# Will this change to a Trainium2 kernel pass its check?

The kernel runs 4 model parts in a row (eva02, gmlpl, whispd, pythia410) on the 8 cores of one Trainium2 chip. It is written with Tile and Bass and kept as a source tree under src/, which a build step joins into one file. The check builds it, runs it in the instruction-level simulator with the race detector on, and compares the outputs with a reference. The source before the change passes.

## The change

~~~diff
--- a/src/eva02/attention.py
+++ b/src/eva02/attention.py
@@ -6,8 +6,9 @@
 from src.eva02 import config as c
 HALF = c.TOKENS // 2
 class Pipeline:
-    def __init__(self, env, p, k, wave, warmers=0):
+    def __init__(self, env, p, k, wave, warmers=0, beside=None):
         self.env, self.nc, self.p, self.k, self.w = env, env.nc, p, k, p.w[wave]
+        self.beside = beside
         self.warmers = warmers
         self.units = [(slot, h) for slot in c.WAVES[wave] for h in range(c.HEADS)]
         self.n = len(self.units)
@@ -91,7 +92,7 @@
                 self.maximum(0)
                 self.exponential(0)
                 self.scores(1)
-                warm(self.env, self.s, self.k, 8)
+                self.beside(self.s) if self.beside else warm(self.env, self.s, self.k, 6)
             if r + 1 < self.n:
                 self.maximum(r + 1)
                 self.exponential(r + 1)
--- a/src/eva02/steps.py
+++ b/src/eva02/steps.py
@@ -7,7 +7,7 @@
 from src.eva02 import ffn, front, own
 def project(env, k, p):
     pairs, a = env.arena.pairs, env.arena
-    w, wb = p.w["a"], p.w["b"]
+    w = p.w["a"]
     with Section(env, "eva_front") as s:
         warm(env, s, k, 12)
         tabs = front.Tables(env, s, p, k)
@@ -18,31 +18,36 @@
         tabs.turn(ready)
         kr = front.Rotation(env, s, p, p.raw[:], p.kk[:], slice(0, c.TOKENS), a.pair(2, front.HALF), p.turnsin[0][:])
         qa = front.Rotation(env, s, p, w.raw[:], w.q[:], slice(0, 256), a.bank(3, 256), p.turnsin[1][:, :256])
-        qb = front.Rotation(env, s, p, wb.raw[:], wb.q[:], slice(256, 640), a.bank(1, 384), p.turnsin[0][:, :384])
         qa.swap(qraw, ready)
         kr.swap(raw, ready)
-        qbraw = front.queries(env, s, p, wb, 0, raw, None)
         kr.cosine(raw, tabs.done, on_pool=True)
         qa.cosine(qraw, tabs.done)
         qa.sine()
         kr.sine()
         qa.add()
         kr.add()
-        vdone = front.values(env, s, p, tabs.copied, ready)
-        qb.swap(qbraw)
-        qb.cosine(qbraw, tabs.done)
-        qb.sine(kr.done)
-        qb.add()
         s.keep(kr.done, p.raw, p.kk)
         s.keep(qa.done, w.raw, w.q)
-        s.keep(qb.done, wb.raw, wb.q)
-        s.keep(s.now("pe"), p.ht, p.wk, p.wq, p.wv, p.rot, k.ident)
-        s.keep(vdone, p.v, pairs[3], pairs[4])
-        s.keep([qb.read, qbraw], pairs[0])
+        s.keep(s.now("pe"), p.ht, p.wk, p.wq, p.rot, k.ident)
+        s.keep(raw, pairs[0])
         s.keep([qa.read, qraw], pairs[1])
         s.keep(kr.read, pairs[2])
-        s.keep(qb.done, *p.turnsin, p.cos, p.sin, p.cols.cols)
-        s.keep(vdone, p.cols.cols, p.bq8)
+        s.keep(tabs.copied, pairs[3])
+        s.keep(ready, pairs[3], pairs[4])
+        s.keep(s.now("dve"), *p.turnsin, p.cos, p.sin, p.cols.cols, p.rot, p.bq8)
+def late_projections(env, s, p, k, pipe):
+    a, wb = env.arena, p.w["b"]
+    vdone = front.values(env, s, p, None, None)
+    qbraw = front.queries(env, s, p, wb, 4, None, None)
+    qb = front.Rotation(env, s, p, wb.raw[:], wb.q[:], slice(256, 640), a.bank(5, 384), p.turnsin[0][:, :384])
+    qb.swap(qbraw)
+    qb.cosine(qbraw, None)
+    qb.sine()
+    qb.add()
+    pipe.mixed[-1], pipe.copied[-2], pipe.copied[-1], s.bank7 = vdone, qbraw, qb.read, vdone
+    s.keep(qb.done, wb.raw, wb.q, p.turnsin[0], p.cos, p.sin)
+    s.keep(s.now("pe"), p.ht, p.wq, p.wv, p.rot)
+    s.keep([vdone, qbraw], p.v, p.bq8)
 def columns(env, k, *sets):
     with Section(env, "columns") as s:
         free = None
--- a/src/schedule.py
+++ b/src/schedule.py
@@ -32,7 +32,8 @@
 TO_DRAM = "R (b a) d -> S b (R a) d"
 def program(env, k, stream, e, g, w, q):
     ea, eb, ga, gb = e.w["a"], e.w["b"], g.w["a"], g.w["b"]
-    pa, pb = Pipeline(env, e, k, "a", 2), Pipeline(env, e, k, "b", 2)
+    pb = Pipeline(env, e, k, "b", 2)
+    pa = Pipeline(env, e, k, "a", 2, lambda s: eva.late_projections(env, s, e, k, pa))
     e.cols2.clear(env)
     w.cols.clear(env)
     eload.first(env, e, stream)
@@ -40,13 +41,13 @@
     eload.second(env, e, stream)
     wload.source(env, w, stream)
     eva.project(env, k, e)
-    eva.columns(env, k, e.cols2, w.cols)
     Source(env, w, k, env.fill)
     eload.third(env, e, stream)
-    gload.weights(env, g, stream)
     with meet(env, "a", ea.land[:]) as m:
         eva.attend(env, pa)
         m.scatter(ea.part[:], a=16)
+    gload.weights(env, g, stream)
+    eva.columns(env, k, e.cols2, w.cols)
     k.select(env)
     with meet(env, "a", ea.rows[:]) as m:
         eva.attend(env, pb, 3)
~~~

## Review

The diff moves the value and second query projections into attend of wave a through a callback named beside. The first hunk edits the pipeline class: which waits do mixed and copied carry there?

~~~text
$ cat -n src/eva02/attention.py | sed -n '1,80p'
1	from concourse.mybir import AluOpType as Alu
2	from concourse.mybir import ActivationFunctionType as Act
3	from src.common.env import AX
4	from src.common.section import wait
5	from src.common.warm import warm
6	from src.eva02 import config as c
7	HALF = c.TOKENS // 2
8	class Pipeline:
9	    def __init__(self, env, p, k, wave, warmers=0):
10	        self.env, self.nc, self.p, self.k, self.w = env, env.nc, p, k, p.w[wave]
11	        self.warmers = warmers
12	        self.units = [(slot, h) for slot in c.WAVES[wave] for h in range(c.HEADS)]
13	        self.n = len(self.units)
14	        self.round, self.turn, self.pair_of = 0, 0, []
15	    def use(self, s):
16	        self.s = s
17	        self.scored, self.top, self.expd, self.normed, self.turned, self.copied, self.valued = ({} for _ in range(7))
18	        self.mixed, self.freed = {}, [None, None]
19	        return self
20	    def take(self):
21	        pair, self.turn = self.turn % 2, self.turn + 1
22	        return pair, self.freed[pair]
23	    def give(self, pair, tick):
24	        self.freed[pair] = tick
25	    def scores(self, u):
26	        slot, h = self.units[u]
27	        nc, p, rows = self.nc, self.p, slice(64 * h, 64 * h + 64)
28	        pair, free = self.take()
29	        self.pair_of.append(pair)
30	        ps = self.env.arena.pair(pair, HALF)
31	        wait(nc.tensor, free)
32	        for i in range(2):
33	            mm = nc.tensor.matmul(ps[:, i, :], lhsT=self.w.q[rows, u // 2 * 128:(u // 2 + 1) * 128], rhs=p.kk[rows, i * HALF:(i + 1) * HALF], start=True, stop=True)
34	        t = self.scored[u] = self.s.pe(mm)
35	        self.s.keep(t, self.w.q, p.kk, self.env.arena.pairs[pair])
36	    def maximum(self, u):
37	        nc, p, pair = self.nc, self.p, self.pair_of[u]
38	        wait(nc.vector, self.scored.get(u), self.expd.get(u - 2))
39	        t = self.top[u] = self.s.dve(nc.vector.tensor_reduce(out=p.neg[u % 2][:], in_=self.env.arena.pair(pair, HALF), axis=AX.XY, op=Alu.max, negate=True))
40	        self.s.keep(t, p.neg[u % 2], self.env.arena.pairs[pair])
41	    def exponential(self, u):
42	        nc, p, pair, i = self.nc, self.p, self.pair_of[u], u % 2
43	        wait(nc.scalar, self.top.get(u), self.turned.get(u - 2))
44	        t = self.expd[u] = self.s.act(nc.scalar.activation(out=p.p[i][:].rearrange("p (i n) -> p i n", i=2), in_=self.env.arena.pair(pair, HALF), func=Act.Exp, bias=p.neg[i][:], accum_out=p.sum[i][:]))
45	        self.give(pair, t)
46	        self.s.keep(t, p.neg[i], p.p[i], p.sum[i], self.env.arena.pairs[pair])
47	    def normalize(self, u):
48	        nc, p, i = self.nc, self.p, u % 2
49	        wait(nc.vector, self.expd.get(u))
50	        wait(nc.vector, self.s.dve(nc.vector.reciprocal(p.sum[i][:], p.sum[i][:])))
51	        t = self.normed[u] = self.s.dve(nc.vector.tensor_scalar(out=p.p[i][:], in0=p.p[i][:], scalar1=p.sum[i][:], scalar2=None, op0=Alu.mult))
52	        self.s.keep(t, p.p[i], p.sum[i])
53	    def transpose(self, u):
54	        nc, p = self.nc, self.p
55	        pt = self.env.arena.bank16(4 + u % 2, c.TOKENS)
56	        wait(nc.tensor, self.normed.get(u), self.copied.get(u - 2))
57	        for j in range(c.SLOTS):
58	            mm = nc.tensor.transpose(pt[:, j * 128:(j + 1) * 128], p.p[u % 2][:, j * 128:(j + 1) * 128], self.k.ident[:])
59	        t = self.turned[u] = self.s.pe(mm)
60	        self.s.keep(t, p.p[u % 2], self.k.ident, self.env.arena.pairs[2])
61	    def copy(self, u):
62	        nc, p, i = self.nc, self.p, u % 2
63	        pt = self.env.arena.bank16(4 + i, c.TOKENS)
64	        if u % 3 == 0 or self.env.fill.left:
65	            wait(nc.vector, self.turned.get(u), self.valued.get(u - 2))
66	            t = self.s.dve(nc.vector.tensor_copy(p.pt[i][:], pt))
67	        else:
68	            wait(nc.scalar, self.turned.get(u), self.valued.get(u - 2))
69	            t = self.s.act(nc.scalar.copy(p.pt[i][:], pt))
70	        self.copied[u] = t
71	        self.s.keep(t, p.pt[i], self.env.arena.pairs[2])
72	    def values(self, u):
73	        slot, h = self.units[u]
74	        nc, p, rows, w = self.nc, self.p, slice(64 * h, 64 * h + 64), self.w
75	        mix = self.env.arena.bank(6, 128)
76	        wait(nc.tensor, self.copied.get(u), self.mixed.get(u // 2 - 1))
77	        for j in range(c.SLOTS):
78	            mm = nc.tensor.matmul(mix[rows, :], lhsT=p.v[:, j, rows], rhs=p.pt[u % 2][:, j * 128:(j + 1) * 128], start=j == 0, stop=j == c.SLOTS - 1)
79	        t = self.valued[u] = self.s.pe(mm)
80	        self.s.keep(t, p.v, p.pt[u % 2], self.env.arena.pairs[3])
~~~

Lines 55, 56, 75 and 76 show bank 4 + u % 2 behind copied[u - 2] and bank 6 behind mixed[u // 2 - 1], so keys -2, -1 and -1 seed the first units. In what order do the stages of the attend body called in the diff and beside run, and who uses s.bank7?

~~~text
$ cat -n src/eva02/attention.py | sed -n '80,140p'
80	        self.s.keep(t, p.v, p.pt[u % 2], self.env.arena.pairs[3])
81	        if h == 1:
82	            i = u // 2
83	            wait(nc.scalar, t)
84	            t = self.mixed[i] = self.s.act(nc.scalar.activation(out=w.mixt[:, i * 128:(i + 1) * 128], in_=mix, func=Act.Identity, bias=p.cols("b_v")))
85	            self.s.keep(t, w.mixt, p.cols.cols, self.env.arena.pairs[3])
86	    def run(self, rounds):
87	        for _ in range(rounds):
88	            r, self.round = self.round, self.round + 1
89	            if r == 0:
90	                self.scores(0)
91	                self.maximum(0)
92	                self.exponential(0)
93	                self.scores(1)
94	                warm(self.env, self.s, self.k, 8)
95	            if r + 1 < self.n:
96	                self.maximum(r + 1)
97	                self.exponential(r + 1)
98	            if r + 2 < self.n:
99	                self.scores(r + 2)
100	            self.env.fill.put(self.s) or warm(self.env, self.s, self.k, self.warmers)
101	            if r < self.n:
102	                self.normalize(r)
103	                self.transpose(r)
104	            if 0 <= r - 1 < self.n:
105	                self.copy(r - 1)
106	                self.values(r - 1)
107	    def out(self, i):
108	        nc, p, w, s = self.nc, self.p, self.w, self.s
109	        pair, free = self.take()
110	        ps = self.env.arena.pair(pair)
111	        wait(nc.tensor, self.mixed.get(i), free)
112	        for h in range(2):
113	            mm = nc.tensor.matmul(ps[:, h, :], lhsT=w.mixt[:, i * 128:(i + 1) * 128], rhs=p.wo[:, h * 512:(h + 1) * 512], start=True, stop=True)
114	        t = s.pe(mm)
115	        wait(nc.vector, t)
116	        a = s.dve(nc.vector.tensor_copy(w.part[:, i, 0:512], ps[:, 0, :]))
117	        wait(nc.scalar, t)
118	        b = s.act(nc.scalar.copy(w.part[:, i, 512:1024], ps[:, 1, :]))
119	        self.give(pair, [a, b])
120	        s.keep(t, w.mixt, p.wo)
121	        s.keep([a, b], w.part, self.env.arena.pairs[pair])
122	    def finish(self):
123	        self.run(self.n + 1 - self.round)
124	        for i in range(self.w.n):
125	            self.out(i)
~~~

The same diff calls front.values, front.queries and front.Rotation from late_projections with banks 4 and 5 and waits of None. What do these functions wait on, which PSUM banks do they write, and what ticks do they return?

~~~text
$ cat -n src/eva02/front.py | sed -n '80,159p'
80	            wait(nc.scalar, turned[kt], tables.free)
81	            ready.append(s.act(nc.scalar.activation(out=p.ht[:, kt, :], in_=ps, func=Act.Identity, scale=g, bias=b)))
82	        else:
83	            wait(nc.vector, turned[kt])
84	            ready.append(s.dve(nc.vector.tensor_scalar(out=p.ht[:, kt, :], in0=ps, scalar1=g, scalar2=b, op0=Alu.mult, op1=Alu.add)))
85	    s.keep(turned[-1], *p.x, *p.xn)
86	    s.keep(ready, p.ga)
87	    return ready
88	def keys_queries(env, s, p, w, ready):
89	    nc, a = env.nc, env.arena
90	    ps, pq = a.pair(0, HALF), a.bank(2, w.n * 128)
91	    t0 = w.slots[0] * 128
92	    for kt in range(c.KT):
93	        wait(nc.tensor, ready[:3], ready[kt])
94	        for h in range(2):
95	            mm = nc.tensor.matmul(ps[:, h, :], lhsT=p.wk[:, kt, :], rhs=p.ht[:, kt, h * HALF:(h + 1) * HALF], start=kt == 0, stop=kt == c.KT - 1)
96	        if kt == c.KT - 1:
97	            t = s.pe(mm)
98	        mm = nc.tensor.matmul(pq, lhsT=p.wq[:, kt, :], rhs=p.ht[:, kt, t0:t0 + w.n * 128], start=kt == 0, stop=kt == c.KT - 1)
99	    wait(nc.scalar, t)
100	    raw = s.act(nc.scalar.activation(out=p.raw[:].rearrange("p (h n) -> p h n", h=2), in_=ps, func=Act.Identity, bias=p.cols("b_k")))
101	    wait(nc.vector, s.pe(mm))
102	    qraw = s.dve(nc.vector.tensor_scalar(out=w.raw[:], in0=pq, scalar1=p.cols("b_q"), scalar2=0.125, op0=Alu.add, op1=Alu.mult))
103	    return raw, qraw
104	class Rotation:
105	    def __init__(self, env, s, p, src, dst, cols, ps, tmp):
106	        self.env, self.s, self.p, self.src, self.dst, self.cols, self.ps, self.tmp = env, s, p, src, dst, cols, ps, tmp
107	        self.two = len(ps.shape) == 3
108	    def view(self, t):
109	        return t.rearrange("p (h n) -> p h n", h=2) if self.two else t
110	    def swap(self, raw, free=None):
111	        nc = self.env.nc
112	        wait(nc.tensor, raw, free)
113	        if self.two:
114	            for h in range(2):
115	                mm = nc.tensor.matmul(self.ps[:, h, :], lhsT=self.p.rot[:], rhs=self.src[:, h * HALF:(h + 1) * HALF], start=True, stop=True)
116	        else:
117	            mm = nc.tensor.matmul(self.ps, lhsT=self.p.rot[:], rhs=self.src, start=True, stop=True)
118	        self.swapped = self.s.pe(mm)
119	    def cosine(self, raw, tables, on_pool=False):
120	        nc = self.env.nc
121	        engine, mark = (nc.gpsimd, self.s.pool) if on_pool else (nc.vector, self.s.dve)
122	        wait(engine, raw, tables)
123	        self.first = mark(engine.tensor_tensor(out=self.dst, in0=self.src, in1=self.p.cos[:, self.cols], op=Alu.mult))
124	    def sine(self, before=None):
125	        nc = self.env.nc
126	        wait(nc.vector, self.swapped, before)
127	        self.read = self.s.dve(nc.vector.tensor_tensor(out=self.view(self.tmp), in0=self.ps, in1=self.view(self.p.sin[:, self.cols]), op=Alu.mult))
128	    def add(self):
129	        wait(self.env.nc.vector, self.first, self.read)
130	        self.done = self.s.dve(self.env.nc.vector.tensor_tensor(out=self.dst, in0=self.dst, in1=self.tmp, op=Alu.add))
131	        return self.done
132	def queries(env, s, p, w, bank, free, ready):
133	    nc = env.nc
134	    t0, n = w.slots[0] * 128, w.n * 128
135	    ps = env.arena.bank(bank, n)
136	    wait(nc.tensor, free, ready)
137	    for kt in range(c.KT):
138	        mm = nc.tensor.matmul(ps, lhsT=p.wq[:, kt, :], rhs=p.ht[:, kt, t0:t0 + n], start=kt == 0, stop=kt == c.KT - 1)
139	    wait(nc.scalar, s.pe(mm))
140	    return s.act(nc.scalar.activation(out=w.raw[:], in_=ps, func=Act.Identity, scale=0.125, bias=p.bq8[:]))
141	def values(env, s, p, free, ready):
142	    nc, a = env.nc, env.arena
143	    wait(nc.tensor, free, ready)
144	    for i in range(c.SLOTS):
145	        ps = a.bank(6 + i // 4, 512)[:, (i % 4) * 128:(i % 4 + 1) * 128]
146	        for kt in range(c.KT):
147	            mm = nc.tensor.matmul(ps, lhsT=p.ht[:, kt, i * 128:(i + 1) * 128], rhs=p.wv[:, kt, :], start=kt == 0, stop=kt == c.KT - 1)
148	        if i == 3:
149	            t = s.pe(mm)
150	    wait(nc.scalar, t)
151	    a1 = s.act(nc.scalar.copy(p.v[:, 0:4, :].rearrange("p i e -> p (i e)"), a.bank(6)))
152	    wait(nc.scalar, s.pe(mm))
153	    return s.act(nc.scalar.copy(p.v[:, 4, :], a.bank(7, 128)))
~~~

Lines 90 to 94 of attention.py put beside after scores(1), and the wait calls of front.py lines 135 to 153 name nothing but their own ticks once free and ready are None. No line shows a reader of s.bank7. Where are bank7, Section, keep and the env fill and arena defined?

~~~text
$ grep -rnE 'bank7|class |def keep|def warm|\.fill\b|turnsin|bq8' src
src/gmlpl/plan.py:6:class Plan:
src/gmlpl/plan.py:30:class Wave:
src/gmlpl/pieces.py:5:class Pieces:
src/gmlpl/pieces.py:23:        wait(nc.vector, t, s.bank7)
src/schedule.py:44:    Source(env, w, k, env.fill)
src/schedule.py:94:    eva.pieces(env, len(env.fill.left))
src/schedule.py:104:    EvaPieces(env, e, k, eb).down(env.fill)
src/schedule.py:112:        eva.pieces(env, len(env.fill.left))
src/schedule.py:141:    GmlpPieces(env, g, k, gb).output(env.fill)
src/schedule.py:147:        eva.pieces(env, len(env.fill.left))
src/schedule.py:166:        stream, env.fill = Stream(env), Fill(env)
src/common/norm.py:10:class NormBuffers:
src/common/warm.py:3:def warm(env, s, k, n):
src/common/warm.py:7:    wait(env.nc.tensor, s.bank7)
src/common/warm.py:15:class Fill:
src/common/warm.py:23:            wait(self.env.nc.tensor, s.bank7)
src/common/warm.py:25:            s.bank7 = [s.bank7, t]
src/common/section.py:3:class Line:
src/common/section.py:26:class Section:
src/common/section.py:29:        self.lines, self.kept, self.bank7 = env.lines, {}, None
src/common/section.py:54:    def keep(self, ticks, *tensors):
src/common/arena.py:7:class Zone:
src/common/arena.py:22:class Arena:
src/common/stream.py:2:class Stream:
src/common/constants.py:5:class Constants:
src/common/columns.py:3:class Columns:
src/common/env.py:7:class Env:
src/common/exchange.py:6:class Meeting:
src/whispd/source.py:5:class Source:
src/whispd/plan.py:5:class Plan:
src/whispd/steps.py:35:        env.fill.put(s, 2) or warm(env, s, k, 6)
src/whispd/steps.py:41:        env.fill.put(s, 1)
src/whispd/cross_attention.py:38:    env.fill.put(s, 2)
src/whispd/cross_attention.py:40:    env.fill.put(s, 1)
src/pythia410/project.py:57:    env.fill.put(s, 1) or warm(env, s, k, 4)
src/pythia410/plan.py:5:class Plan:
src/pythia410/steps.py:12:        env.fill.put(s, 2) or warm(env, s, k, 8)
src/pythia410/attention.py:41:    env.fill.put(s, 1) or warm(env, s, k, 5)
src/build.py:43:class Module:
src/build.py:112:            self.edit(n.lineno, line.index(n.name.encode(), line.index(b"class " if isinstance(n, ast.ClassDef) else b"def ", n.col_offset) + 4), n.name, self.prefix + n.name)
(59 lines in all)
~~~

The third file of the diff is src/schedule.py, whose hunks move columns and gload.weights and build pa after pb. In what order do the loads, Source, attend of waves a and b and the later weight loads run around these lines?

~~~text
$ cat -n src/schedule.py | sed -n '1,80p'
1	from concourse import mybir
2	from concourse.mybir import dt
3	from src.common.constants import Constants
4	from src.common.env import Env
5	from src.common.exchange import SPREAD, STATS, meet
6	from src.common.stream import Stream
7	from src.common.warm import Fill
8	from src.eva02 import config as ec
9	from src.eva02 import load as eload
10	from src.eva02 import steps as eva
11	from src.eva02.attention import Pipeline
12	from src.eva02.pieces import Pieces as EvaPieces
13	from src.eva02.plan import Plan as EvaPlan
14	from src.gmlpl import config as gc
15	from src.gmlpl import load as gload
16	from src.gmlpl import steps as gmlp
17	from src.gmlpl.pieces import Pieces as GmlpPieces
18	from src.gmlpl.plan import Plan as GmlpPlan
19	from src.pythia410 import cache as pcache
20	from src.pythia410 import config as pc
21	from src.pythia410 import load as pload
22	from src.pythia410 import steps as pythia
23	from src.pythia410.plan import Plan as PythiaPlan
24	from src.whispd import config as wc
25	from src.whispd import enter as wenter
26	from src.whispd import load as wload
27	from src.whispd import steps as whisp
28	from src.whispd.plan import Plan as WhispPlan
29	from src.whispd.source import Source
30	ZONES = (("const", 1792), ("front", 43520), ("main", 22528), ("wave_a", 33920), ("wave_b", 44288), ("side", 58496), ("link", 8192))
31	ORDERED = {mybir.EngineType.PE, mybir.EngineType.Activation, mybir.EngineType.DVE, mybir.EngineType.Pool}
32	TO_DRAM = "R (b a) d -> S b (R a) d"
33	def program(env, k, stream, e, g, w, q):
34	    ea, eb, ga, gb = e.w["a"], e.w["b"], g.w["a"], g.w["b"]
35	    pa, pb = Pipeline(env, e, k, "a", 2), Pipeline(env, e, k, "b", 2)
36	    e.cols2.clear(env)
37	    w.cols.clear(env)
38	    eload.first(env, e, stream)
39	    wload.mask(env, w)
40	    eload.second(env, e, stream)
41	    wload.source(env, w, stream)
42	    eva.project(env, k, e)
43	    eva.columns(env, k, e.cols2, w.cols)
44	    Source(env, w, k, env.fill)
45	    eload.third(env, e, stream)
46	    gload.weights(env, g, stream)
47	    with meet(env, "a", ea.land[:]) as m:
48	        eva.attend(env, pa)
49	        m.scatter(ea.part[:], a=16)
50	    k.select(env)
51	    with meet(env, "a", ea.rows[:]) as m:
52	        eva.attend(env, pb, 3)
53	        eva.own_rows(env, k, e, "a", pb)
54	        m.gather(ea.xn[:], SPREAD, a=16)
55	    wload.attention_weights(env, w, stream, after=ea.x1)
56	    with meet(env, "b", eb.land[:]) as m:
57	        eva.attend(env, pb)
58	        m.scatter(eb.part[:], a=16)
59	    with meet(env, "a", ea.st_all[:]) as m:
60	        eva.gate(env, k, e, "a")
61	        m.gather(ea.st_rows[:], STATS)
62	    wload.ffn_weights(env, w, stream, after=ea.ht)
63	    with meet(env, "b", eb.rows[:]) as m:
64	        eva.own_rows(env, k, e, "b", 2)
65	        m.gather(eb.xn[:], SPREAD, a=16)
66	    with meet(env, "a", ea.land[:]) as m:
67	        eva.down(env, k, e, "a")
68	        m.scatter(ea.part[:], a=16)
69	    eva.gate(env, k, e, "b", [0])
70	    with meet(env, "a", ga.rows[:], env.y0[0:2]) as m:
71	        eva.finish(env, k, e, "a", 2)
72	        gmlp.norm_rows(env, g, "a", ea.out)
73	        m.gather(ga.xn[:], SPREAD, a=16)
74	        m.gather(ea.out[:], TO_DRAM, a=16)
75	    eva.gate(env, k, e, "b", [1])
76	    gmlp.ahead(env, k, g)
77	    with meet(env, "a", ga.st_all[:]) as m:
78	        gmlp.project_in(env, k, g, "a", main=False)
79	        m.gather(ga.st_rows[:], STATS)
80	    wenter.residual_rows(env, w)
~~~

Lines 44 to 53 show Source, eload.third and gload.weights issued before attend(pa), and grep places bank7 in warm.py, section.py and gmlpl/pieces.py. How does Section enter, keep and release tensors, and so which tick guards a tensor whose access was kept only later?

~~~text
$ cat -n src/common/section.py | sed -n '1,80p'
1	from collections import namedtuple
2	Tick = namedtuple("Tick", "line n")
3	class Line:
4	    def __init__(self, tc, name, step=1):
5	        self.sem, self.step, self.n = tc.alloc_semaphore(name), step, 0
6	    def mark(self, inst):
7	        inst.then_inc(self.sem, self.step)
8	        self.n += self.step
9	        return Tick(self, self.n)
10	    @property
11	    def now(self):
12	        return Tick(self, self.n)
13	def flat(ticks):
14	    for t in ticks:
15	        if isinstance(t, (list, tuple)) and not isinstance(t, Tick):
16	            yield from flat(t)
17	        elif t is not None:
18	            yield t
19	def wait(engine, *ticks):
20	    top = {}
21	    for t in flat(ticks):
22	        if t.n > top.get(t.line, 0):
23	            top[t.line] = t.n
24	    for line, n in top.items():
25	        engine.wait_ge(line.sem, n)
26	class Section:
27	    def __init__(self, env, name):
28	        self.env, self.name, self.done = env, name, {}
29	        self.lines, self.kept, self.bank7 = env.lines, {}, None
30	    def __enter__(self):
31	        for line in self.lines.values():
32	            line.n = 0
33	        self.guard = self.env.tc.tile_critical(name=self.name, done=self.done)
34	        self.guard.__enter__()
35	        return self
36	    def __exit__(self, *error):
37	        if error[0] is None:
38	            for (_, line), (tensor, n) in self.kept.items():
39	                self.done.setdefault((line.sem, n), []).append(tensor[:])
40	            for line in self.lines.values():
41	                if line.n:
42	                    self.done.setdefault((line.sem, line.n), [])
43	        return self.guard.__exit__(*error)
44	    def pe(self, inst):
45	        return self.lines["pe"].mark(inst)
46	    def act(self, inst):
47	        return self.lines["act"].mark(inst)
48	    def dve(self, inst):
49	        return self.lines["dve"].mark(inst)
50	    def pool(self, inst):
51	        return self.lines["pool"].mark(inst)
52	    def now(self, name):
53	        return self.lines[name].now
54	    def keep(self, ticks, *tensors):
55	        for tick in flat([ticks]):
56	            for tensor in tensors:
57	                key = tensor.name, tick.line
58	                if tick.n > self.kept.get(key, (None, 0))[1]:
59	                    self.kept[key] = tensor, tick.n
~~~

Line 13 of src/schedule.py imports the EVA Plan from src.eva02.plan. Which zone do ht, wk, wq, wv, raw, turnsin, cos, sin, bq8 and wave b's raw hold, and what later tensors overlay them?

~~~text
$ cat -n src/eva02/plan.py | sed -n '1,80p'
1	from src.common.arena import F32
2	from src.common.columns import Columns
3	from src.common.norm import NormBuffers, STATS
4	from src.eva02 import config as c
5	class Plan:
6	    def __init__(self, env, k):
7	        a, s = env.arena, env.src
8	        t = a["front"].take
9	        self.x = [t(f"e_x{i}", [128, c.D]) for i in range(c.SLOTS)]
10	        self.xn = [t(f"e_xn{i}", [128, c.D]) for i in range(c.SLOTS)]
11	        self.ht = t("e_ht", [128, c.KT, c.TOKENS])
12	        self.wk, self.wq, self.wv = (t(f"e_w{n}", [128, c.KT, c.COLS]) for n in "kqv")
13	        self.cs = t("e_cs", [128, 2, c.SLOTS, 32])
14	        self.csx = t("e_csx", [128, 2, c.SLOTS, 128])
15	        self.ga16 = t("e_ga16", [128, 2, c.KT])
16	        self.ga = t("e_ga", [128, 2, c.KT], F32)
17	        self.raw = t("e_rawk", [128, c.TOKENS])
18	        self.ln1 = [NormBuffers(a["front"], f"e_ln1_{i}", 128, c.D, k.power) for i in range(c.SLOTS)]
19	        self.turnsin = [t("e_turnsin0", [128, c.TOKENS])]
20	        a["front"].rewind()
21	        self.wgu = t("e_wgu", [128, c.KT, 2, c.FF])
22	        self.wdown = t("e_wdown", [c.FFW, c.FFK, c.D])
23	        t = a["main"].take
24	        self.brow = [None, t("e_brow1", [1, c.D])]
25	        self.bgu = t("e_bgu", [1, 2, c.FF])
26	        self.silu = [t(f"e_silu{i}", [128, c.FF]) for i in range(2)]
27	        vec = [(n, s("eva02_" + n), 128) for n in ("g_m", "b_m")] + [(n, s("eva02_" + n), c.FFW) for n in ("g_hid", "b_hid")]
28	        self.cols2 = Columns(env, a["main"], "e2", 6, vec)
29	        env.main_free = a["main"].at
30	        self.brow[0] = t("e_brow0", [1, c.D])
31	        self.cos = t("e_cos", [128, c.TOKENS])
32	        self.sin = t("e_sin", [128, c.TOKENS])
33	        self.rot = t("e_rot", [128, 128])
34	        self.turnsin.append(t("e_turnsin1", [128, 384]))
35	        self.bq8 = t("e_bq8", [128, 1], F32)
36	        self.kk = t("e_kk", [128, c.TOKENS])
37	        self.v = t("e_v", [128, c.SLOTS, c.COLS])
38	        self.neg = [t(f"e_neg{i}", [128, 1], F32) for i in range(2)]
39	        self.sum = [t(f"e_sum{i}", [128, 1], F32) for i in range(2)]
40	        self.p = [t(f"e_p{i}", [128, c.TOKENS]) for i in range(2)]
41	        self.pt = [t(f"e_pt{i}", [128, c.TOKENS]) for i in range(2)]
42	        self.wo = t("e_wo", [128, c.D])
43	        self.w = {w: Wave(env, a["wave_" + w], k, w) for w in c.WAVES}
44	        self.cols = Columns(env, a["main"], "e", 6, [(n, s("eva02_" + n), 128) for n in ("b_q", "b_k", "b_v")])
45	class Wave:
46	    def __init__(self, env, zone, k, w):
47	        t, n, own = zone.take, len(c.WAVES[w]), c.own_rows(w)
48	        self.name, self.slots, self.own, self.n = w, c.WAVES[w], own, n
49	        self.land = t(f"e_land_{w}", [128, n, c.D])
50	        self.rows = t(f"e_rows_{w}", [128, n, c.D])
51	        self.ht = t(f"e_ht2_{w}", [128, c.KT, n * 128])
52	        self.part = t(f"e_part_{w}", [128, n, c.D])
53	        self.raw = t(f"e_raw_{w}", [128, n * 128])
54	        self.q = t(f"e_q_{w}", [128, n * 128])
55	        self.mixt = t(f"e_mixt_{w}", [128, n * 128])
56	        self.xo = t(f"e_xo_{w}", [own, c.D])
57	        self.x1 = t(f"e_x1_{w}", [own, c.D], F32)
58	        self.xn = t(f"e_xn2_{w}", [own, c.D])
59	        self.ln = NormBuffers(zone, f"e_ln2_{w}", own, c.D, k.power)
60	        self.hid = t(f"e_hid_{w}", [128, n, c.FF])
61	        self.hst = t(f"e_hst_{w}", [128, n, STATS], F32)
62	        self.st_rows = t(f"e_str_{w}", [n * STATS, 128], F32)
63	        self.st_all = t(f"e_sta_{w}", [n * STATS, 8, 128], F32)
64	        self.mv = t(f"e_mv_{w}", [128, n, 2], F32)
65	        self.hidt = t(f"e_hidt_{w}", [c.FFW, c.FFK, n * 128])
66	        self.out = env.arena["link"].take(f"e_out_{w}", [own, c.D])
~~~

The diff edits project in src/eva02/steps.py and deletes several keeps there. What do project, columns and attend hold before the change, and which tiles does each section keep?

~~~text
$ cat -n src/eva02/steps.py | sed -n '1,80p'
1	from concourse.mybir import ActivationFunctionType as Act
2	from src.common import shared_stats
3	from src.common.rows import turn_slots
4	from src.common.section import Section, wait
5	from src.common.warm import prime, warm
6	from src.eva02 import config as c
7	from src.eva02 import ffn, front, own
8	def project(env, k, p):
9	    pairs, a = env.arena.pairs, env.arena
10	    w, wb = p.w["a"], p.w["b"]
11	    with Section(env, "eva_front") as s:
12	        warm(env, s, k, 12)
13	        tabs = front.Tables(env, s, p, k)
14	        normed = front.norm(env, s, p, {4: tabs.columns})
15	        tabs.expand()
16	        ready = front.turn(env, s, p, k, normed, tabs)
17	        raw, qraw = front.keys_queries(env, s, p, w, ready)
18	        tabs.turn(ready)
19	        kr = front.Rotation(env, s, p, p.raw[:], p.kk[:], slice(0, c.TOKENS), a.pair(2, front.HALF), p.turnsin[0][:])
20	        qa = front.Rotation(env, s, p, w.raw[:], w.q[:], slice(0, 256), a.bank(3, 256), p.turnsin[1][:, :256])
21	        qb = front.Rotation(env, s, p, wb.raw[:], wb.q[:], slice(256, 640), a.bank(1, 384), p.turnsin[0][:, :384])
22	        qa.swap(qraw, ready)
23	        kr.swap(raw, ready)
24	        qbraw = front.queries(env, s, p, wb, 0, raw, None)
25	        kr.cosine(raw, tabs.done, on_pool=True)
26	        qa.cosine(qraw, tabs.done)
27	        qa.sine()
28	        kr.sine()
29	        qa.add()
30	        kr.add()
31	        vdone = front.values(env, s, p, tabs.copied, ready)
32	        qb.swap(qbraw)
33	        qb.cosine(qbraw, tabs.done)
34	        qb.sine(kr.done)
35	        qb.add()
36	        s.keep(kr.done, p.raw, p.kk)
37	        s.keep(qa.done, w.raw, w.q)
38	        s.keep(qb.done, wb.raw, wb.q)
39	        s.keep(s.now("pe"), p.ht, p.wk, p.wq, p.wv, p.rot, k.ident)
40	        s.keep(vdone, p.v, pairs[3], pairs[4])
41	        s.keep([qb.read, qbraw], pairs[0])
42	        s.keep([qa.read, qraw], pairs[1])
43	        s.keep(kr.read, pairs[2])
44	        s.keep(qb.done, *p.turnsin, p.cos, p.sin, p.cols.cols)
45	        s.keep(vdone, p.cols.cols, p.bq8)
46	def columns(env, k, *sets):
47	    with Section(env, "columns") as s:
48	        free = None
49	        for cols in sets:
50	            wait(env.nc.tensor, free)
51	            free = cols.turn(env, k.ident, s)
52	            s.keep(free, cols.cols, env.arena.pairs[3])
53	def pieces(env, n):
54	    if n:
55	        with Section(env, "pieces") as s:
56	            env.fill.put(s, n)
57	def attend(env, pipe, rounds=None):
58	    with Section(env, "eva_attend") as s:
59	        pipe.use(s)
60	        pipe.run(rounds) if rounds else pipe.finish()
61	def own_rows(env, k, p, wave, pair, idle=0):
62	    with Section(env, f"eva_own_{wave}") as s:
63	        warm(env, s, k, idle)
64	        own.after_attention(env, s, p, k, p.w[wave], pair if isinstance(pair, int) else pair.take()[0])
65	def gate(env, k, p, wave, slots=None, idle=0):
66	    w, pairs = p.w[wave], env.arena.pairs
67	    slots = range(w.n) if slots is None else slots
68	    with Section(env, f"eva_gate_{wave}") as s:
69	        warm(env, s, k, idle)
70	        ready = None
71	        if 0 in slots:
72	            ready = turn_slots(env, s, k, w.rows, w.ht, (4, 5, 6), p.cols2, "g_m", "b_m", (1, 3, 5))
73	            s.keep(ready[-3:], pairs[2], pairs[3])
74	            s.keep(ready, p.cols2.cols)
75	        prime(env, s, k, Act.Silu)
76	        used = {}
77	        for i in slots:
78	            used[i] = ffn.gate_slot(env, s, p, k, w, i, i % 2, ready if i == slots[0] else None, used.get(i - 2, [None])[0])
79	        if w.n - 1 in slots:
80	            t = shared_stats.turn_out(env, s, k, w.hst, w.st_rows, 6, used[w.n - 1][1], ready)
~~~

Plan lines 20 to 22 rewind the front zone and take wgu and wdown from its start, where x and xn come first and ht, wq and wv follow. Section lines 38 and 39 list each kept tensor in done under the last tick kept for it on each line. The diff leaves eload.third before attend(pa). Which loads write these overlays, and in which of first, second and third?

~~~text
$ grep -rnE . src/eva02/load.py
1:from concourse import bass
2:from src.eva02 import config as c
3:def by_k(ap):
4:    return ap.rearrange("(k p) n -> p k n", p=128)
5:def first(env, p, stream):
6:    s, x = env.src, env.src("eva02_x")
7:    w = {n: [(t, t[:], s("eva02_w_" + n).rearrange("(p k) n -> p k n", p=128))] for t, n in ((p.wk, "k"), (p.wq, "q"), (p.wv, "v"))}
8:    tables = [(p.cs, p.cs[:, i], s("eva02_" + n).rearrange("(s p) e -> p s e", p=128)) for i, n in enumerate(("cos", "sin"))]
9:    stream.load(*[[(p.x[i], p.x[i][:], x[tile * 128:(tile + 1) * 128, :])] for i, tile in enumerate(c.ORDER)], w["v"])
10:    gains = [(p.ga16, p.ga16[:, i], s("eva02_" + n).rearrange("(p k) -> p k", p=128)) for i, n in enumerate(("g_a", "b_a"))]
11:    stream.load(gains, w["k"], w["q"], p.cols.loads(), tables, queue="act")
12:def second(env, p, stream):
13:    s, me = env.src, env.rank_on(env.nc.sync)
14:    stream.load([(p.wo, p.wo[:], s("eva02_w_o"))], p.cols2.loads())
15:    rows = []
16:    for w in p.w.values():
17:        for i, slot in enumerate(w.slots):
18:            rows.append((w.xo, w.xo[16 * i:16 * i + 16, :], s("eva02_x")[bass.ds(me * 16 + c.ORDER[slot] * 128, 16), :]))
19:    rows += [(p.brow[i], p.brow[i][:], s("eva02_b_" + n).unsqueeze(0)) for i, n in enumerate(("o", "down"))]
20:    stream.load(rows)
21:def third(env, p, stream, after=None):
22:    s = env.src
23:    gu = [(p.wgu, p.wgu[:, :, i, :], by_k(s("eva02_w_" + n))) for i, n in enumerate(("gate", "up"))]
24:    stream.load(gu, [(p.bgu, p.bgu[:, i, :], s("eva02_b_" + n).unsqueeze(0)) for i, n in enumerate(("gate", "up"))])
25:    stream.load([(p.wdown, p.wdown[:], s("eva02_w_down").rearrange("(j p) n -> p j n", p=c.FFW))])
~~~

The shown lines of front.py begin at 80, so the producers of tabs.copied, tabs.done, cos, sin and bq8 are unread. Which engine writes each, and in which banks, and do the changed keeps in project cover them?

~~~text
$ cat -n src/eva02/front.py | sed -n '1,80p'
1	from concourse.mybir import AluOpType as Alu
2	from concourse.mybir import ActivationFunctionType as Act
3	from src.common.norm import row_apply, row_stats
4	from src.common.section import wait
5	from src.eva02 import config as c
6	ON_ACT = (1, 3, 5)
7	HALF = c.TOKENS // 2
8	def norm(env, s, p, beside):
9	    nc, out = env.nc, []
10	    for i in range(c.SLOTS):
11	        buf = p.ln1[i]
12	        t = row_stats(env, s, buf, p.x[i][:], c.EPS)
13	        if i < c.SLOTS - 1:
14	            wait(nc.vector, buf.aggregated)
15	            u = s.dve(nc.vector.tensor_scalar(out=buf.mv[:, 0:1], in0=buf.mv[:, 0:1], scalar1=-1.0, scalar2=None, op0=Alu.mult))
16	            wait(nc.gpsimd, t, u)
17	            t = s.pool(nc.gpsimd.tensor_tensor(out=buf.mv[:, 0:1], in0=buf.mv[:, 0:1], in1=buf.mv[:, 1:2], op=Alu.mult))
18	            wait(nc.scalar, t)
19	            out.append(s.act(nc.scalar.activation(out=p.xn[i][:], in_=p.x[i][:], func=Act.Identity, scale=buf.mv[:, 1:2], bias=buf.mv[:, 0:1])))
20	            s.keep(out[-1], buf.mv)
21	        else:
22	            out.append(row_apply(env, s, buf, p.xn[i][:], p.x[i][:], t))
23	        if i in beside:
24	            beside[i]()
25	    return out
26	class Tables:
27	    def __init__(self, env, s, p, k):
28	        self.env, self.s, self.p, self.k = env, s, p, k
29	        self.rows_turned = p.cols.turn_pe(env, k.ident, s)
30	    def expand(self):
31	        nc, p, s = self.env.nc, self.p, self.s
32	        self.expanded = []
33	        for i in range(2):
34	            for two in range(2):
35	                dst = p.csx[:, i].rearrange("p s (h e two) -> p s h e two", h=c.HEADS, two=2)[:, :, :, :, two]
36	                src = p.cs[:, i].unsqueeze(2).to_broadcast([128, c.SLOTS, c.HEADS, 32])
37	                t = s.pool(nc.gpsimd.tensor_copy(dst, src))
38	            self.expanded.append(t)
39	        s.keep(t, p.cs)
40	    def turn(self, ready):
41	        nc, p, s = self.env.nc, self.p, self.s
42	        for i in range(2):
43	            ps = self.env.arena.bank16(6 + i, c.TOKENS)
44	            wait(nc.tensor, self.expanded[i], ready[6 + i])
45	            for j, tile in enumerate(c.ORDER):
46	                tr = nc.tensor.transpose(ps[:, j * 128:(j + 1) * 128], p.csx[:, i, tile, :], self.k.ident[:])
47	            u = s.pe(tr)
48	            wait(nc.vector, u)
49	            self.done = self.copied = s.dve(nc.vector.tensor_copy((p.cos, p.sin)[i][:], ps))
50	        s.keep(u, p.csx)
51	    def columns(self):
52	        nc, p, s = self.env.nc, self.p, self.s
53	        s.keep(s.dve(nc.vector.tensor_copy(p.ga[:], p.ga16[:])), p.ga16)
54	        ct = p.cols.turn_dve(self.env, s, self.rows_turned)
55	        wait(nc.vector, ct)
56	        self.bq8 = s.dve(nc.vector.tensor_scalar(out=p.bq8[:], in0=p.cols("b_q"), scalar1=0.125, scalar2=None, op0=Alu.mult))
57	        pairs = p.rot[:].rearrange("p (e two) -> p e two", two=2)
58	        ident = self.k.ident[:].rearrange("p (e two) -> p e two", two=2)
59	        nc.vector.tensor_scalar_mul(pairs[:, :, 0], ident[:, :, 1], -1.0)
60	        self.free = s.dve(nc.vector.tensor_copy(pairs[:, :, 1], ident[:, :, 0]))
61	def turn(env, s, p, k, normed, tables):
62	    nc, a = env.nc, env.arena
63	    turned = [None] * c.KT
64	    def block(kt, i):
65	        tr = nc.tensor.transpose(a.bank16(kt, c.TOKENS)[:, i * 128:(i + 1) * 128], p.xn[i][:, kt::c.KT], k.ident[:])
66	        if i == c.SLOTS - 1:
67	            turned[kt] = s.pe(tr)
68	    for i in range(c.SLOTS):
69	        wait(nc.tensor, normed[i])
70	        for kt in range(6):
71	            block(kt, i)
72	    wait(nc.tensor, tables.free)
73	    for kt in (6, 7):
74	        for i in range(c.SLOTS):
75	            block(kt, i)
76	    ready = []
77	    for kt in range(c.KT):
78	        ps, g, b = a.bank16(kt, c.TOKENS), p.ga[:, 0, kt:kt + 1], p.ga[:, 1, kt:kt + 1]
79	        if kt in ON_ACT:
80	            wait(nc.scalar, turned[kt], tables.free)
~~~

Load.py lines 23 to 25 put wgu and wdown in third. Front.py lines 43 to 49 write cos and sin from banks 6 and 7 on vector. The diff moves the w.cols turn behind attend(pa), while schedule.py line 44 registers Source in the fill that attend runs. Do Source's pieces read w.cols, and which banks do they use?

~~~text
$ cat -n src/whispd/source.py | sed -n '1,60p'
1	from concourse.mybir import ActivationFunctionType as Act
2	from src.common.section import wait
3	from src.common.warm import BANK
4	from src.whispd import config as c
5	class Source:
6	    def __init__(self, env, p, k, fill):
7	        self.env, self.nc, self.p, self.k = env, env.nc, p, k
8	        for kt in range(c.KT):
9	            fill.add(lambda s, kt=kt: self.turn(s, kt))
10	        for g in range(len(c.GROUPS)):
11	            for h in range(2):
12	                fill.add(lambda s, g=g, h=h: self.keys(s, g, h))
13	        for i in range(c.ST):
14	            fill.add(lambda s, i=i: self.values(s, i))
15	    def turn(self, s, kt):
16	        nc, p = self.nc, self.p
17	        ps = self.env.arena.bank16(BANK, c.SRC)
18	        for i in range(c.ST):
19	            tr = nc.tensor.transpose(ps[:, i * 128:(i + 1) * 128], p.mem[:, i, kt * 128:(kt + 1) * 128], self.k.ident[:])
20	        t = s.pe(tr)
21	        wait(nc.scalar, t)
22	        u = s.act(nc.scalar.copy(p.memt[:, kt, :], ps))
23	        s.keep(t, p.mem, self.k.ident)
24	        s.keep(u, p.memt)
25	        return u
26	    def keys(self, s, g, h):
27	        nc, p, (x, m) = self.nc, self.p, c.GROUPS[g]
28	        ps, cols = self.env.arena.bank(BANK, 384, m), slice(h * 384, (h + 1) * 384)
29	        for kt in range(c.KT):
30	            mm = nc.tensor.matmul(ps, lhsT=p.wckv[:, kt, 0, x:x + m], rhs=p.memt[:, kt, cols], start=kt == 0, stop=kt == c.KT - 1)
31	        t = s.pe(mm)
32	        wait(nc.scalar, t)
33	        u = s.act(nc.scalar.activation(out=p.ckt[g][:, cols], in_=ps, func=Act.Identity, bias=p.cols(f"b_ck{g}")))
34	        s.keep(t, p.wckv, p.memt)
35	        s.keep(u, p.ckt[g], p.cols.cols)
36	        return u
37	    def values(self, s, i):
38	        nc, p = self.nc, self.p
39	        ps = self.env.arena.bank(BANK, c.COLS)
40	        nc.tensor.matmul(ps, lhsT=self.k.ones[:], rhs=p.bv[:, 1, :], start=True, stop=False)
41	        for kt in range(c.KT):
42	            mm = nc.tensor.matmul(ps, lhsT=p.memt[:, kt, i * 128:(i + 1) * 128], rhs=p.wckv[:, kt, 1, :], start=False, stop=kt == c.KT - 1)
43	        t = s.pe(mm)
44	        wait(nc.scalar, t)
45	        u = s.act(nc.scalar.copy(p.cv[:, i, :], ps))
46	        s.keep(t, p.memt, p.wckv, self.k.ones, p.bv)
47	        s.keep(u, p.cv)
48	        return u
~~~

Yes: keys at source.py line 33 reads b_ck from the whispd columns, which the diff turns only after attend(pa); it follows KT turn pieces. From the plan overlay and the fill: what are KT, FF and FFK, and how many pieces does put run?

~~~text
$ grep -rnE '^[A-Z0-9, ]*\b(KT|FF|FFK|WAVES|D)\b[A-Z0-9, ]* = |def put|range\(n\)|\.pop|self\.pairs|self\.left|^BANK|"front"|def rewind|self\.at\b|pairs\[4\]' src
src/gmlpl/config.py:2:D = 768
src/gmlpl/config.py:3:KT = D // 128
src/gmlpl/config.py:10:WAVES = {"a": (0, 1), "b": (2, 3)}
src/gmlpl/plan.py:9:        t = a["front"].take
src/gmlpl/plan.py:10:        env.gmlp_weights = a["front"].at
src/schedule.py:30:ZONES = (("const", 1792), ("front", 43520), ("main", 22528), ("wave_a", 33920), ("wave_b", 44288), ("side", 58496), ("link", 8192))
src/common/warm.py:2:BANK = 7
src/common/warm.py:8:    for _ in range(n):
src/common/warm.py:17:        self.env, self.left = env, []
src/common/warm.py:19:        self.left.append(work)
src/common/warm.py:20:    def put(self, s, n=1):
src/common/warm.py:21:        found = bool(self.left)
src/common/warm.py:22:        for _ in range(min(n, len(self.left))):
src/common/warm.py:24:            t = self.left.pop(0)(s)
src/common/arena.py:9:        self.nc, self.name, self.start, self.end, self.at, self.high = nc, name, start, end, start, start
src/common/arena.py:15:        assert self.at + size <= self.end, f"zone {self.name}: {name} needs {size} bytes, {self.end - self.at} left"
src/common/arena.py:16:        tensor = self.nc.alloc_sbuf_tensor_at(name, list(shape), dtype, offset=self.at)
src/common/arena.py:17:        self.at += size
src/common/arena.py:18:        self.high = max(self.high, self.at)
src/common/arena.py:20:    def rewind(self, to=None):
src/common/arena.py:21:        self.at = self.start if to is None else to
src/common/arena.py:32:        self.pairs = [nc.alloc_psum_tensor(f"banks{i}", [128, 1 + (i < 3), 512], F32) for i in range(5)]
src/common/arena.py:36:        return [self.pairs[i] for i in sorted({HOME[b] for b in banks})]
src/common/arena.py:38:        return self.pairs[HOME[i]][:rows, i % 2 if i < 6 else 0, :n]
src/common/arena.py:40:        return self.pairs[HOME[i]][:].bitcast(BF16)[:rows, i % 2 if i < 6 else 0, :n]
src/common/arena.py:42:        return self.pairs[i][:rows, :, :n]
src/common/rows.py:11:        for b in range(n):
src/common/own.py:21:        for b in range(n):
src/common/exchange.py:8:        self.cc, self.left = cc, list(zip(dsts, cc.sems))
src/common/exchange.py:10:        dst, sem = self.left.pop(0)
src/common/shared_stats.py:24:    for i in range(n):
src/whispd/config.py:3:D = 768
src/whispd/config.py:4:KT = D // 128
src/whispd/config.py:14:FF = 384
src/pythia410/config.py:2:D = 1024
src/pythia410/config.py:3:KT = D // 128
src/pythia410/config.py:10:FF = 512
src/pythia410/plan.py:15:        a["front"].rewind()
src/pythia410/plan.py:16:        self.vc = a["front"].take("p_vc", [128, c.B, c.COLS])
src/pythia410/plan.py:17:        self.brow = [a["front"].take(f"p_brow{i}", [1, c.D]) for i in range(2)]
(51 lines in all)
~~~

The answer is partial: printed lines give whispd KT = 768 // 128 = 6, a default of one piece per put, and banks 6 and 7 as tensors pairs[3] and pairs[4]. EVA's FF and FFK were not printed. Plan.py shapes and the zone size 33920 bound them. The entry waits of tile_critical remain unread. Does the changed kernel pass the check?

## Verdict

1. The change runs wave b's query projection and V inside attend(pa), after scores(1), and moves the columns turn and gload.weights behind it.
2. PSUM: scores use banks 0 to 3. Late work uses 6 and 7 (V), 4 (queries) and 5 (swap). transpose(0), transpose(1) and values(0) wait on copied[-2] = qbraw, copied[-1] = qb.read and mixed[-1] = vdone (attention.py 56, 76). Warm and fill wait on s.bank7 = vdone. No wait cycle appears.
3. Columns: Source.keys reads b_ck (source.py 33), now turned later. Wave a has 2 x 2 = 4 units, so finish runs 5 rounds and puts 5 pieces. The first 6 are turn pieces, so keys starts in pb, behind columns.
4. Overlay: eload.third still precedes attend(pa). e_ht starts at 5 x 2048 + 5 x 2048 = 20480. With FF <= 128 FFK, 32 FF + 2048 FFK is at most 19200. wgu and wdown stay below e_ht. gload.weights, whose tiles follow, is now behind the section.
5. Releases: tabs.copied covers pairs[3], and the dve tick covers cos, sin, rot and bq8. That attend's entry waits for these together is likely but unread, and weighed as open. The overlay weighs most and comes out clear.

Forecast: passes.

## The check

~~~text
tile_stack_eva02_gmlpl_whispd_pythia410.py: 50 modules, 2455 lines
Relative error of output 0 in the simulator: 5.331e-03
Relative error of output 1 in the simulator: 6.437e-03
Relative error of output 2 in the simulator: 7.844e-03
Relative error of output 3 in the simulator: 8.276e-03
1 passed
~~~

## What the pass rests on

The check passed, so the open point on attend's entry waits did not fire. The waits on vdone and qbraw in mixed, bank7 and copied[-2] are backed by swap's wait on qbraw at front.py line 112, though copied[-1] = qb.read is a later DVE tick that it does not cover. Placement likely weighs more. From plan.py line 22: do GMLP's front weights reach e_ht, wq or wv, which late_projections reads?

~~~text
$ cat -n src/gmlpl/plan.py | sed -n '1,30p'
1	from concourse import bass
2	from src.common.arena import F32
3	from src.common.columns import Columns
4	from src.common.norm import NormBuffers, STATS
5	from src.gmlpl import config as c
6	class Plan:
7	    def __init__(self, env, k):
8	        a, s = env.arena, env.src
9	        t = a["front"].take
10	        env.gmlp_weights = a["front"].at
11	        self.win = t("g_win", [128, c.KT, 2, c.CH])
12	        self.wout = t("g_wout", [128, c.CK, c.D])
13	        self.wpos = t("g_wpos", [128, c.TILES, c.TOKENS])
14	        self.wt = t("g_wt", [128, c.TILES, c.TOKENS])
15	        self.gs = t("g_gs", [128, c.CH])
16	        self.bs = t("g_bs", [128, c.CH])
17	        self.v = [t(f"g_v{i}", [128, c.CH]) for i in range(c.TILES)]
18	        t = a["link"].take
19	        self.bv = t("g_bv", [1, c.CH])
20	        self.bpos = t("g_bpos", [1, c.TOKENS])
21	        self.bout = t("g_bout", [1, c.D])
22	        me = env.rank_on(env.nc.sync)
23	        vec = [(n, s("gmlpl_" + n + "0"), 128) for n in ("g_a", "b_a")]
24	        vec += [("b_u", env.ins["gmlpl_b_in0"][bass.ds(me * c.CH, c.CH)], 128)]
25	        self.cols = Columns(env, a["link"], "g", 6, vec)
26	        for w in c.WAVES:
27	            a["wave_" + w].rewind()
28	        self.w = {w: Wave(env, a["wave_" + w], k, w) for w in c.WAVES}
29	        self.part3 = a["wave_a"].take("g_part3", [96, c.D])
30	class Wave:
~~~

The verdict left EVA's FF and FFK as a bound only, since the earlier list ended before that file. Which values do they and the other sizes hold in src/eva02/config.py, to give the exact end of wdown in front?

~~~text
$ grep -rnE . src/eva02/config.py
1:ORDER = (1, 2, 3, 4, 0)
2:SLOTS = len(ORDER)
3:TOKENS = 128 * SLOTS
4:D = 1024
5:KT = D // 128
6:HEADS = 2
7:HD = 64
8:COLS = HEADS * HD
9:FF = 336
10:FFK, FFW = 3, 112
11:EPS = 1e-6
12:WAVES = {"a": (0, 1), "b": (2, 3, 4)}
13:ALL8 = ("core_a", "core_b", "hbm")
14:SHARDS = {
15:    "eva02_w_q": (None, ALL8), "eva02_w_k": (None, ALL8), "eva02_w_v": (None, ALL8),
16:    "eva02_b_q": (ALL8,), "eva02_b_k": (ALL8,), "eva02_b_v": (ALL8,),
17:    "eva02_w_o": (ALL8, None),
18:    "eva02_w_gate": (None, ALL8), "eva02_w_up": (None, ALL8), "eva02_b_gate": (ALL8,), "eva02_b_up": (ALL8,),
19:    "eva02_g_hid": (ALL8,), "eva02_b_hid": (ALL8,), "eva02_w_down": (ALL8, None),
20:}
21:def own_rows(wave):
22:    return 16 * len(WAVES[wave])
~~~

With gload.weights back ahead of attend(pa), its contents decide what is overwritten. Which tiles does src/gmlpl/load.py load in weights?

~~~text
$ grep -rnE . src/gmlpl/load.py
1:from concourse import bass
2:from src.gmlpl import config as c
3:def weights(env, p, stream, after=None):
4:    s, me = env.src, env.rank_on(env.nc.sync)
5:    by_k = lambda ap: ap.rearrange("(k p) n -> p k n", p=128)
6:    win = [(p.win, p.win[:, :, i, :], by_k(s("gmlpl_w_in0")[:, bass.ds(me * c.CH + i * c.INNER, c.CH)])) for i in (1, 0)]
7:    stream.load([(p.wpos, p.wpos[:], s("gmlpl_w_pos0").rearrange("(i p) n -> p i n", p=128))], win, after=after)
8:    rows = [
9:        (p.bv, p.bv[:], env.ins["gmlpl_b_in0"][bass.ds(me * c.CH + c.INNER, c.CH)].unsqueeze(0)),
10:        (p.bpos, p.bpos[:], s("gmlpl_b_pos0").rearrange("a b -> b a")),
11:        (p.bout, p.bout[:], s("gmlpl_b_out0").unsqueeze(0)),
12:        (p.gs, p.gs[:], s("gmlpl_g_s0").partition_broadcast(128)),
13:        (p.bs, p.bs[:], s("gmlpl_b_s0").partition_broadcast(128)),
14:    ]
15:    stream.load(rows, p.cols.loads(), [(p.wout, p.wout[:], s("gmlpl_w_out0").rearrange("(j p) n -> p j n", p=128))])
~~~

The sizes of the GMLP tiles in front depend on its config. Which values do KT and the like hold in src/gmlpl/config.py?

~~~text
$ grep -rnE . src/gmlpl/config.py
1:ALL8 = ("core_a", "core_b", "hbm")
2:D = 768
3:KT = D // 128
4:CH = 384
5:CK = CH // 128
6:INNER = 3072
7:TILES = 4
8:TOKENS = 128 * TILES
9:EPS = 1e-5
10:WAVES = {"a": (0, 1), "b": (2, 3)}
11:OWN = 32
12:SHARDS = {"gmlpl_g_s0": (ALL8,), "gmlpl_b_s0": (ALL8,), "gmlpl_w_out0": (ALL8, None)}
~~~

Config values give wgu 10752 bytes and wdown 6144, so the GMLP tiles start at 16896. g_win spans 16896 to 26112, g_wout to 30720 and g_wpos to 34816, across e_ht (20480 to 30720) and e_wq (32768 to 34816). Does restoring the earlier place of gload.weights fail the check?

The position of gload.weights after attend(pa) keeps e_ht and e_wq intact until values and queries in late_projections have read them. eva.project no longer holds their last reads. With the call back behind eload.third, the loads of g_win, g_wout and g_wpos come before attend(pa) in program order, so its late reads do not hold them back, and they write over bytes 16896 to 34816 of the front zone. The late matmuls then read e_ht and e_wq, whose bytes belong to the GMLP weights, so the simulator should report a bad read.

~~~diff
--- a/src/schedule.py
+++ b/src/schedule.py
@@ -43,10 +43,10 @@
     eva.project(env, k, e)
     Source(env, w, k, env.fill)
     eload.third(env, e, stream)
+    gload.weights(env, g, stream)
     with meet(env, "a", ea.land[:]) as m:
         eva.attend(env, pa)
         m.scatter(ea.part[:], a=16)
-    gload.weights(env, g, stream)
     eva.columns(env, k, e.cols2, w.cols)
     k.select(env)
     with meet(env, "a", ea.rows[:]) as m:
~~~

The bad read should be in a late_projections matmul, likely in front.values, that reads e_ht where bytes were last written through g_win or g_wout ("potentially conflicting with").

~~~text
tile_stack_eva02_gmlpl_whispd_pythia410.py: 50 modules, 2455 lines
E   concourse.bass_interp.WorkerFailure: Worker process crashed during simulation: 1 (exit code 1), 2 (exit code 1), 3 (exit code 1), 4 (exit code 1), 5 (exit code 1), 6 (exit code 1), 7 (exit code 1), 8 (exit code 1)
E   Worker 1 raised RuntimeError: Attempt to read data for sbuf tensor timed_kernel/e_ht_126 (id: 28) accessed memory that's potentially conflicting with
E     - timed_kernel/g_win_211 (debug: Some(OpDebugInfo(OpDebugInfoData { op_name: None, tensorizer_id: None, filename: Some("tile_stack_eva02_gmlpl_whispd_pythia410.py"), lineno: Some(102), bass_funcname: Some("common_arena__Zone.take"), kernel_name: Some("test_tile_stack_eva02_gmlpl_whispd_pythia410:timed_kernel"), 
E    [len(self.mem_ids) = 256]
E   caused by RuntimeError: in instruction I-753: OpDebugInfo(OpDebugInfoData { op_name: None, tensorizer_id: None, filename: Some("tile_stack_eva02_gmlpl_whispd_pythia410.py"), lineno: Some(1207), bass_funcname: Some("eva02_front__values"), kernel_name: Some("test_tile_stack_eva02_gmlpl_whispd_pythia410:timed_kernel"), 
E   (The other workers' errors are in this exception's `raised`, and on stderr.)
1 failed
~~~

## Why

In src/schedule.py the changed kernel issues gload.weights after attend(pa), where late_projections makes the last reads of e_ht and e_wq. By the plan and config sizes, g_win, g_wout and g_wpos fill bytes 16896 to 34816 of the front zone, across both tiles. With the call back between eload.third and attend(pa), the run failed: an instruction of front.values read e_ht over bytes conflicting with g_win. wgu and wdown end at 16896, below e_ht at 20480. The runs do not isolate the seeded copied, mixed and bank7 ticks, the moved columns turn or the changed keeps. In these runs, the kernel held with gload.weights issued after the section with the last projection reads of e_ht, and failed with it issued before that section.

Read before the verdict: src/eva02/attention.py:1-80, src/eva02/attention.py:80-140, src/eva02/front.py:80-159, src/schedule.py:1-80, src/common/section.py:1-80, src/eva02/plan.py:1-80, src/eva02/steps.py:1-80, src/eva02/front.py:1-80, src/whispd/source.py:1-60.
